# Will this change to a Trainium2 kernel pass its check?

The kernel runs 3 model parts in a row (wavlm, owsm, tinymoe) on the 8 cores of one Trainium2 chip. It is written with Tile and Bass and kept as a source tree under src/, which a build step joins into one file. The check builds it, runs it in the instruction-level simulator with the race detector on, and compares the outputs with a reference. The source before the change passes.

## The change

~~~diff
--- a/src/common/mm.py
+++ b/src/common/mm.py
@@ -1,6 +1,6 @@
 from src.common.hw import P
 def mm(cx, out, lhsT, rhs, start=False, stop=False):
-    cx.nc.tensor.matmul(out, lhsT, rhs, start=start, stop=stop, skip_group_check=True)
+    cx.last_mm = cx.nc.tensor.matmul(out, lhsT, rhs, start=start, stop=stop, skip_group_check=True)
 def spread(ap, n):
     p, m = ap.shape
     return ap.unsqueeze(2).to_broadcast([p, m, n])
--- a/src/common/toeplitz.py
+++ b/src/common/toeplitz.py
@@ -1,17 +1,10 @@
 from concourse import bass
-from src.common.hw import BF
-COPIES, GROUP = 8, 16
-class Windows:
-    def __init__(self, cx, name, vectors):
-        self.cx, (self.heads, self.n) = cx, vectors.shape
-        self.pitch = -(-self.heads * self.n // 1024) * 1024
-        self.copies = cx.nc.dram_tensor(name, [COPIES, self.pitch], BF)
-        size = self.heads * self.n
-        cx.nc.sync.dma_start(out=self.copies[:, 0:size], in_=bass.AP(vectors, 0, [[0, COPIES], [1, size]]))
-    def load(self, tile, first, step, queue, group=GROUP):
-        pairs, span = [], tile.shape[2]
-        for g in range(tile.shape[0] // group):
-            src = bass.AP(self.copies, g * self.pitch + first + step * g, [[1, group], [self.n, self.heads], [1, span]])
-            pairs.append((tile[group * g : group * (g + 1)], src))
-        self.cx.stream.load([tile[:], self.copies[:, :]], pairs, queue)
+QUARTER = 32
+def base_rows(vectors, first, step, rows, width):
+    heads, n = vectors.shape
+    return bass.AP(vectors, first, [[step, rows], [n, heads], [1, width]])
+def spread_rows(cx, tile, base, shift):
+    span = tile.shape[2]
+    for a in range(4):
+        cx.nc.gpsimd.tensor_copy(tile[QUARTER * a : QUARTER * (a + 1)], base[0:QUARTER, :, shift * a : shift * a + span])
 
--- a/src/owsm/load.py
+++ b/src/owsm/load.py
@@ -1,6 +1,7 @@
 import numpy as np
 from concourse import bass
 from src.common.hw import CORES, P
+from src.common.toeplitz import base_rows, spread_rows
 from src.owsm.config import HALF, KT, MLP, WIDE
 from src.owsm.plan import DOWN, MERGE, UP, WO, WOUT
 def load_vectors(cx, t):
@@ -32,7 +33,11 @@
     mask = t.mask[:].rearrange("p u n -> p (u n)")
     loads.append((mask, table[bass.ds(cx.pid, 1), :].to_broadcast([HALF, 2 * WIDE])))
     cx.stream.load([x[:] for x in tiles], loads)
-def load_first(cx, t, windows):
+def load_bias(cx, t):
+    base = t.toep32
+    cx.stream.load([base[:]], [(base[:], base_rows(cx.ins["owsm_pos_bias"], 0, 1, 32, base.shape[2]))])
+    spread_rows(cx, t.toep[:], base[:], 32)
+def load_first(cx, t):
     nc, ins, s = cx.nc, cx.ins, cx.stream
     pairs = []
     for half in range(2):
@@ -40,16 +45,19 @@
         cols = ins["owsm_w_in"][:, bass.ds(at, 256)].rearrange("(k p) n -> p k n", p=P)
         pairs += [(t.win[:, k : k + 4, half * 256 : (half + 1) * 256], cols[:, k : k + 4, :]) for k in (0, 4)]
     s.load([t.win[:]], pairs)
+def load_qkv(cx, t):
+    nc, ins, s = cx.nc, cx.ins, cx.stream
     pairs = []
     for i, key in enumerate("qkv"):
         w = ins["owsm_w_" + key][:, :].rearrange("(k p) n -> p k n", p=P)
         pairs += [(t.wqkv[:, k : k + 4, i * P : (i + 1) * P], w[:, k : k + 4, :]) for k in (0, 4)]
     s.load([t.wqkv[:]], pairs)
-    windows.load(t.toep[:], 0, 32, nc.sync, group=32)
 def load_branches(cx, t):
     s, ins = cx.stream, cx.ins
     s.rows(t, WO, ins["owsm_w_o"][:, :], cut=4)
     s.rows(t, WOUT, ins["owsm_w_out"][:, :], cut=4)
+def load_merge(cx, t):
+    s, ins = cx.stream, cx.ins
     for branch, name in enumerate(MERGE):
         at = cx.nc.sync.snap(cx.pid % 2 * (HALF * P) + branch * KT * P)
         s.rows(t, [name], ins["owsm_w_merge"][bass.ds(at, HALF * P), :])
--- a/src/owsm/plan.py
+++ b/src/owsm/plan.py
@@ -33,6 +33,7 @@
     )
     t.put(book, **{f"prob{i}": ([P, TOK], BF) for i in range(3)})
     t.put(book, **{f"probT{i}": ([P, QT, P], BF) for i in range(3)})
+    t.put(Book("attn", attn_start), toep32=([32, HEADS, SPAN + 96], BF))
     book = Book("attn", attn_start)
     t.put(book, **{n: ([P, KT // 2, D // 2], BF) for n in WO + WOUT})
     t.put(book, **{n: ([P, HALF, D], BF) for n in MERGE})
--- a/src/schedule.py
+++ b/src/schedule.py
@@ -3,7 +3,6 @@
 from src.common.exchange import Exchange
 from src.common.hw import BF, CORES
 from src.common.tables import use
-from src.common.toeplitz import Windows
 from src.common.weave import finish, step, warm, weave
 from src.owsm import attend as o_attend
 from src.owsm import cgmlp as o_cgmlp
@@ -36,12 +35,12 @@
 TRANSFERS = ["w_mix", "w_ffn1_x", "w_ffn1_y", "w_ffn0_x", "w_ffn0_y", "w_y1", "w_y0"]
 TRANSFERS += ["o_x", "o_stats", "o_mix", "o_gated", "o_merge", "o_ffn_x", "o_ffn_y", "o_y1", "t_x", "t_parts"]
 def run(tc, ins, outs):
-    cx = Ctx(tc, ins, outs)
-    w = w_plan(cx)
-    o = o_plan(cx, w.swap_end, w.after_out, w.after_y0)
-    t = t_plan(cx, o.swap_end)
-    open_exchange(cx, w, o, t)
     with tc.manual_schedule(engines=ORDERED):
+        cx = Ctx(tc, ins, outs)
+        w = w_plan(cx)
+        o = o_plan(cx, w.swap_end, w.after_out, w.after_y0)
+        t = t_plan(cx, o.swap_end)
+        open_exchange(cx, w, o, t)
         f0 = wavlm(cx, w, o, t)
         ready = owsm(cx, w, o, t, f0)
         tinymoe(cx, w, o, t, ready)
@@ -55,20 +54,18 @@
     tiles = [w.got, w.peer0, w.peer1, w.back0, w.back1, o.xh, o.stats, o.mixes, o.gateds, o.back, o.hpeer, o.fback, t.hall, t.parts]
     cx.exchange = Exchange(cx, [x[:] for x in tiles] + w.y0_all + [o.y1_all], TRANSFERS)
 def wavlm(cx, w, o, t):
-    use(cx, "exp")
-    w_windows = Windows(cx, "w_windows", cx.ins["wavlm_pos_bias"])
-    w_load.clear(cx, w)
     warm(cx, 7, 10)
     w_load.load_inputs(cx, w)
     w_load.load_vectors(cx, w)
-    w_load.load_bias(cx, w, w_windows)
+    w_load.load_bias(cx, w)
+    w_load.clear(cx, w)
+    use(cx, "exp")
     w_load.load_own(cx, w)
     w_load.load_weights(cx, w)
     w_load.load_rows(cx, w)
     o_load.load_vectors(cx, o)
     t_load.load_vectors(cx, t)
     o_prep.clear(cx, o)
-    o_windows = Windows(cx, "o_windows", cx.ins["owsm_pos_bias"])
     w_load.turn_tokens(cx, w)
     w.pack.turn(7)
     w_qkv.two_heads(cx, w)
@@ -77,19 +74,16 @@
     finish(w_attend.attend(cx, w))
     w_attend.send_mix(cx, w)
     w_load.turn_own(cx, w)
-    finish(o_prep.prepare(cx, o, 2))
-    warm(cx, 7, 12)
-    first = w_attend.take_mix(cx, w)
-    cx.stream.after(first)
-    o_load.load_first(cx, o, o_windows)
+    warm(cx, 7, 14)
+    cx.stream.after(w_attend.take_mix(cx, w))
+    o_load.load_first(cx, o)
+    o_load.load_bias(cx, o)
     one, zero = w_out.out_proj(cx, w, 1, 3, 4), w_out.out_proj(cx, w, 0, 1, 2)
     step(one, 3)
     step(zero)
     step(one)
     step(zero)
     finish(one)
-    o_load.load_branches(cx, o)
-    t_load.load_past(cx, t, "keys")
     f1 = w_ffn.make_ffn(cx, w, 1, ((0, 5), (6, 7)), (4, 3))
     f1.give_tokens()
     finish(f1.ups(0), zero)
@@ -97,14 +91,25 @@
     f1.activate(0)
     f0 = w_ffn.make_ffn(cx, w, 0, ((1, 2), (6, 7)), (2, 3))
     f0.give_tokens()
-    finish(f0.ups(0), f1.ups(1))
+    ups = f1.ups(1)
+    finish(f0.ups(0))
+    step(ups)
+    cx.stream.after(cx.last_mm)
+    o_load.load_qkv(cx, o)
+    finish(ups)
     f1.activate(1)
     use(cx, "exp")
     finish(f1.downs(1))
     f1.give_sums()
     finish(f1.downs(0))
     ups = f0.ups(1)
-    weave(w_ffn.last_norm(cx, w, 1, f1, 0), ups)
+    last = w_ffn.last_norm(cx, w, 1, f1, 0)
+    step(last)
+    cx.stream.after(cx.last_mm)
+    o_load.load_branches(cx, o)
+    t_load.load_past(cx, t, "keys")
+    finish(o_prep.prepare(cx, o, 5))
+    weave(last, ups)
     weave(o_hand.take_over(cx, o, w.y0T[:, :, W_OWN + PART :], 0), ups)
     finish(ups)
     return f0
@@ -118,9 +123,11 @@
     f0.give_sums()
     finish(f0.downs(0))
     f0.park(w.parked)
-    o_load.load_ffn(cx, o)
     finish(o_prep.fold_qkv(cx, o, 5))
     o_cgmlp.inputs(cx, o, (6, 7))
+    cx.stream.after(cx.last_mm)
+    o_load.load_merge(cx, o)
+    o_load.load_ffn(cx, o)
     use(cx, "exp")
     o_attend.queries_keys(cx, o, (0, 1))
     weave(o_cgmlp.local_stats(cx, o, 4), o_attend.values(cx, o, (3, 5)))
@@ -131,16 +138,19 @@
     finish(o_cgmlp.gate(cx, o, (6, 7)))
     o_win.send_gated(cx, o)
     keys = t_load.turn_keys(cx, t, (0, 1))
-    t_load.load_past(cx, t, "vals")
-    t_load.load_weights(cx, t)
-    t_load.load_out(cx, t)
     last = w_ffn.last_norm(cx, w, 0, f0, 3)
     weave(last, keys)
     finish(w_finish.turn_back(cx, w, 1, 4), w_finish.turn_back(cx, w, 0, 5))
     finish(keys)
     finish(o_merge.attention_branch(cx, o, 0))
     o_merge.smooth(cx, o, 0, 1)
-    finish(o_merge.gated_branch(cx, o, 2))
+    gated = o_merge.gated_branch(cx, o, 2)
+    step(gated)
+    cx.stream.after(cx.last_mm)
+    t_load.load_past(cx, t, "vals")
+    t_load.load_weights(cx, t)
+    t_load.load_out(cx, t)
+    finish(gated)
     o_merge.smooth(cx, o, 1, 3)
     ready = t_load.prepare(cx, t, (0, 1))
     weave(o_merge.merge(cx, o, own, (4, 5)), ready)
--- a/src/wavlm/load.py
+++ b/src/wavlm/load.py
@@ -1,6 +1,7 @@
 from concourse import bass
 from src.common.hw import BF, P
 from src.common.mm import transpose_tiles
+from src.common.toeplitz import base_rows, spread_rows
 from src.wavlm.config import BLOCK, D, KT, OWN, PART, QT, TAIL, W
 from src.wavlm.plan import DOWN, UP
 def clear(cx, t):
@@ -13,16 +14,19 @@
 def load_inputs(cx, t):
     nc, ins, s = cx.nc, cx.ins, cx.stream
     for tile, key in ((t.wq, "w_q"), (t.wk, "w_k")):
-        s.load([tile[:]], [(tile[:], ins["wavlm_" + key][:, :].rearrange("(p k) n -> p k n", k=KT))])
+        s.load([tile[:]], [(tile[:], ins["wavlm_" + key][:, :].rearrange("(p k) n -> p k n", k=KT))], nc.scalar)
     block = nc.sync.snap(cx.pid // 4 * BLOCK)
     rows = ins["wavlm_x"][bass.ds(block, BLOCK), :].rearrange("(t p) d -> p t d", p=P)
     for i in range(QT):
-        nc.sync.dma_start(out=t.x[:, i, :], in_=rows[:, i, :])
+        s.load([t.x[i][:]], [(t.x[i][:], rows[:, i, :])])
     s.load([t.wv[:]], [(t.wv[:], ins["wavlm_w_v"][:, :].rearrange("(p k) n -> p k n", k=KT))])
-def load_bias(cx, t, windows):
-    q = cx.nc.scalar
-    windows.load(t.head[:], 896, 64, q, group=64)
-    windows.load(t.tail[:], BLOCK, TAIL, q)
+def load_bias(cx, t):
+    bias = cx.ins["wavlm_pos_bias"]
+    cx.stream.load([t.head32[:]], [(t.head32[:], base_rows(bias, 896, 1, 32, t.head32.shape[2]))], cx.nc.scalar)
+    pairs = [(t.tail32[PART * c : PART * (c + 1)], base_rows(bias, BLOCK + TAIL * c, 1, PART, t.tail32.shape[2])) for c in range(2)]
+    cx.stream.load([t.tail32[:]], pairs, cx.nc.scalar)
+    spread_rows(cx, t.head[:], t.head32[:], 32)
+    spread_rows(cx, t.tail[:], t.tail32[:], 2 * TAIL)
 def load_vectors(cx, t):
     ins = cx.ins
     for key in ("b_q", "b_k", "g_a", "b_a", "g_m", "b_m"):
@@ -37,12 +41,12 @@
     cx.stream.load([tile[:] for tile, _ in tiles], pairs)
 def load_own(cx, t):
     nc, x = cx.nc, cx.ins["wavlm_x"]
+    pairs = []
     for b in range(2):
         at = b * OWN
-        first = nc.sync.snap(cx.pid * PART + b * BLOCK)
-        nc.sync.dma_start(out=t.own[at : at + PART, :], in_=x[bass.ds(first, PART), :])
-        first = nc.sync.snap(cx.pid * TAIL + b * BLOCK + P)
-        nc.sync.dma_start(out=t.own[at + PART : at + OWN, :], in_=x[bass.ds(first, TAIL), :])
+        for first, n, row in ((cx.pid * PART + b * BLOCK, PART, at), (cx.pid * TAIL + b * BLOCK + P, TAIL, at + PART)):
+            pairs.append((t.own[row : row + n, :], x[bass.ds(nc.sync.snap(first), n), :]))
+    cx.stream.load([t.own[:]], pairs)
 def load_weights(cx, t):
     ins, s = cx.ins, cx.stream
     wo = ins["wavlm_w_o"][:, :].rearrange("(j r) n -> r j n", r=W)
@@ -52,7 +56,7 @@
 def turn_tokens(cx, t):
     for i in range(QT):
         ps = cx.arena.bank(i, "w_xT_ps", BF)
-        transpose_tiles(cx, [ps[:, k * P : (k + 1) * P] for k in range(KT)], [t.x[:, i, k::KT] for k in range(KT)])
+        transpose_tiles(cx, [ps[:, k * P : (k + 1) * P] for k in range(KT)], [t.x[i][:, k::KT] for k in range(KT)])
         src = ps[:, 0:D].rearrange("p (k n) -> p k n", k=KT)
         cx.nc.vector.tensor_copy(t.xT[:, :, i * P : (i + 1) * P], src)
 def turn_own(cx, t):
--- a/src/wavlm/plan.py
+++ b/src/wavlm/plan.py
@@ -2,7 +2,7 @@
 from src.common.hw import BF, F32, P
 from src.common.norm import NormTiles
 from src.common.pack import Pack
-from src.wavlm.config import BLOCK, D, HEADS, HID, HT, KT, OWN, PART, QT, SPAN, W
+from src.wavlm.config import BLOCK, D, HEADS, HID, HT, KT, OWN, PART, QT, SPAN, TAIL, W
 UP = [f"up{i}" for i in range(KT // 2)]
 DOWN = [f"down{i}" for i in range(HT // 4)]
 def make_plan(cx):
@@ -37,10 +37,13 @@
         send=([P, QT, W], BF),
     )
     mark = book.at
-    t.put(book, x=([P, QT, D], BF))
+    t.put(book, **{f"x{i}_": ([P, D], BF) for i in range(QT)})
     book.at = mark
     t.put(book, **{f"prob{i}": ([P, BLOCK], BF) for i in range(3)})
     t.put(book, **{f"probT{i}": ([P, QT, P], BF) for i in range(3)})
+    book = Book("mid")
+    t.put(book, head32=([32, HEADS, BLOCK + 96], BF), tail32=([32, HEADS, SPAN + 6 * TAIL], BF))
+    keep(t, "x", [t.fresh(f"x{i}_") for i in range(QT)])
     book = Book("ffn")
     t.put(book, **{name: ([P, 2, HID // 2], BF) for name in UP})
     t.put(book, **{name: ([P, 4, D], BF) for name in DOWN})
~~~

## Review

The change replaces the windowed bias loads with base rows plus gpsimd copies, moves several loads later behind stream.after, and splits tile x. Which files make up src/, so that the stream, tables and plan code can be found?

~~~text
$ wc -l src/*
    1 src/NAME
  206 src/build.py
   61 src/common/arena.py
   60 src/common/attention.py
   16 src/common/consts.py
   11 src/common/conv.py
   15 src/common/ctx.py
   44 src/common/exchange.py
   12 src/common/hw.py
   28 src/common/mm.py
   39 src/common/norm.py
   32 src/common/pack.py
   66 src/common/pair_ffn.py
   19 src/common/routes.py
   28 src/common/stream.py
    7 src/common/tables.py
   16 src/common/toeplitz.py
   23 src/common/weave.py
    8 src/main.py
   55 src/owsm/attend.py
   53 src/owsm/cgmlp.py
   33 src/owsm/config.py
   14 src/owsm/handover.py
   58 src/owsm/load.py
   37 src/owsm/merge.py
   37 src/owsm/mlp.py
   93 src/owsm/plan.py
   47 src/owsm/prepare.py
   21 src/owsm/windows.py
  175 src/schedule.py
   38 src/tinymoe/attend.py
   20 src/tinymoe/config.py
   19 src/tinymoe/finish.py
   53 src/tinymoe/load.py
   40 src/tinymoe/plan.py
   43 src/tinymoe/qkv.py
   61 src/wavlm/attend.py
   23 src/wavlm/config.py
   33 src/wavlm/ffn.py
   20 src/wavlm/finish.py
   61 src/wavlm/load.py
   19 src/wavlm/out_proj.py
   80 src/wavlm/plan.py
   35 src/wavlm/qkv.py
 1860 total
~~~

The listing names src/common/stream.py with 28 lines, src/common/tables.py, src/schedule.py and three plan files. How does the stream issue its loads, on which queue, and what does its after method do?

~~~text
$ cat -n src/common/stream.py | sed -n '1,28p'
1	from concourse import mybir
2	RING = 14
3	WAIT = mybir.DependencyInfo(mybir.DependencyClass.Sync, mybir.DependencyReason.DATA)
4	class Stream:
5	    def __init__(self, cx):
6	        self.cx, self.n, self.held = cx, 0, None
7	        self.sems = [cx.tc.alloc_semaphore(f"stream{i}") for i in range(RING)]
8	    def after(self, instruction):
9	        self.held = instruction
10	    def load(self, tiles, pairs, queue=None):
11	        cx = self.cx
12	        sem = self.sems[self.n % RING]
13	        self.n += 1
14	        queue = queue or cx.nc.sync
15	        with cx.tc.tile_critical(name=f"load{self.n}", done={(sem, 16 * len(pairs)): list(tiles)}) as section:
16	            for out, in_ in pairs:
17	                queue.dma_start(out=out, in_=in_).then_inc(sem, 16)
18	        if self.held is not None:
19	            cx.tc.add_manual_dep(section, self.held.ins.name, WAIT, reason="load after a transfer")
20	            self.held = None
21	    def rows(self, plan, names, matrix, cut=2):
22	        rows = matrix.rearrange("(k p) n -> p k n", p=128)
23	        at = 0
24	        for name in names:
25	            tile = getattr(plan, name)
26	            k = tile.shape[1]
27	            self.load([tile[:]], [(tile[:, i : i + cut, :], rows[:, at + i : at + i + cut, :]) for i in range(0, k, cut)])
28	            at += k
~~~

The listing gives src/schedule.py 175 lines. In which order does the unchanged schedule issue loads and compute, and which engines does ORDERED name?

~~~text
$ cat -n src/schedule.py | sed -n '1,80p'
1	from concourse import mybir
2	from src.common.ctx import Ctx
3	from src.common.exchange import Exchange
4	from src.common.hw import BF, CORES
5	from src.common.tables import use
6	from src.common.toeplitz import Windows
7	from src.common.weave import finish, step, warm, weave
8	from src.owsm import attend as o_attend
9	from src.owsm import cgmlp as o_cgmlp
10	from src.owsm import handover as o_hand
11	from src.owsm import load as o_load
12	from src.owsm import merge as o_merge
13	from src.owsm import mlp as o_mlp
14	from src.owsm import prepare as o_prep
15	from src.owsm import windows as o_win
16	from src.owsm.config import D as O_D
17	from src.owsm.config import OWN as O_OWN
18	from src.owsm.plan import make_plan as o_plan
19	from src.tinymoe import attend as t_attend
20	from src.tinymoe import finish as t_finish
21	from src.tinymoe import load as t_load
22	from src.tinymoe import qkv as t_qkv
23	from src.tinymoe.config import SEQ
24	from src.tinymoe.plan import make_plan as t_plan
25	from src.wavlm import attend as w_attend
26	from src.wavlm import ffn as w_ffn
27	from src.wavlm import finish as w_finish
28	from src.wavlm import load as w_load
29	from src.wavlm import out_proj as w_out
30	from src.wavlm import qkv as w_qkv
31	from src.wavlm.config import D as W_D
32	from src.wavlm.config import OWN as W_OWN
33	from src.wavlm.config import PART
34	from src.wavlm.plan import make_plan as w_plan
35	ORDERED = {getattr(mybir.EngineType, e) for e in ("PE", "Activation", "DVE", "SP")}
36	TRANSFERS = ["w_mix", "w_ffn1_x", "w_ffn1_y", "w_ffn0_x", "w_ffn0_y", "w_y1", "w_y0"]
37	TRANSFERS += ["o_x", "o_stats", "o_mix", "o_gated", "o_merge", "o_ffn_x", "o_ffn_y", "o_y1", "t_x", "t_parts"]
38	def run(tc, ins, outs):
39	    cx = Ctx(tc, ins, outs)
40	    w = w_plan(cx)
41	    o = o_plan(cx, w.swap_end, w.after_out, w.after_y0)
42	    t = t_plan(cx, o.swap_end)
43	    open_exchange(cx, w, o, t)
44	    with tc.manual_schedule(engines=ORDERED):
45	        f0 = wavlm(cx, w, o, t)
46	        ready = owsm(cx, w, o, t, f0)
47	        tinymoe(cx, w, o, t, ready)
48	    cx.close()
49	def open_exchange(cx, w, o, t):
50	    dram = cx.nc.dram_tensor
51	    y0 = [dram(f"y0_block{b}", [CORES - 1, W_OWN, W_D], BF) for b in range(2)]
52	    w.__dict__["y0_all"] = [y[:, :, :] for y in y0]
53	    o.__dict__["y1_all"] = dram("y1_rows", [CORES - 1, O_OWN, O_D], BF)[:, :, :]
54	    cx.nc.gpsimd.memset(t.parts[:], 0.0)
55	    tiles = [w.got, w.peer0, w.peer1, w.back0, w.back1, o.xh, o.stats, o.mixes, o.gateds, o.back, o.hpeer, o.fback, t.hall, t.parts]
56	    cx.exchange = Exchange(cx, [x[:] for x in tiles] + w.y0_all + [o.y1_all], TRANSFERS)
57	def wavlm(cx, w, o, t):
58	    use(cx, "exp")
59	    w_windows = Windows(cx, "w_windows", cx.ins["wavlm_pos_bias"])
60	    w_load.clear(cx, w)
61	    warm(cx, 7, 10)
62	    w_load.load_inputs(cx, w)
63	    w_load.load_vectors(cx, w)
64	    w_load.load_bias(cx, w, w_windows)
65	    w_load.load_own(cx, w)
66	    w_load.load_weights(cx, w)
67	    w_load.load_rows(cx, w)
68	    o_load.load_vectors(cx, o)
69	    t_load.load_vectors(cx, t)
70	    o_prep.clear(cx, o)
71	    o_windows = Windows(cx, "o_windows", cx.ins["owsm_pos_bias"])
72	    w_load.turn_tokens(cx, w)
73	    w.pack.turn(7)
74	    w_qkv.two_heads(cx, w)
75	    w_qkv.third_head(cx, w)
76	    w_qkv.values(cx, w)
77	    finish(w_attend.attend(cx, w))
78	    w_attend.send_mix(cx, w)
79	    w_load.turn_own(cx, w)
80	    finish(o_prep.prepare(cx, o, 2))
~~~

Stream uses a ring of 14 semaphores, sync queue by default, and after attaches a dependency to the next load. ORDERED at line 35 names PE, Activation, DVE and SP, not Pool. Where does the wavlm plan put its tiles, x and mid included?

~~~text
$ cat -n src/wavlm/plan.py | sed -n '1,80p'
1	from src.common.arena import Book, Plan
2	from src.common.hw import BF, F32, P
3	from src.common.norm import NormTiles
4	from src.common.pack import Pack
5	from src.wavlm.config import BLOCK, D, HEADS, HID, HT, KT, OWN, PART, QT, SPAN, W
6	UP = [f"up{i}" for i in range(KT // 2)]
7	DOWN = [f"down{i}" for i in range(HT // 4)]
8	def make_plan(cx):
9	    t = Plan(cx.arena, "w_")
10	    book = Book("attn")
11	    t.put(
12	        book,
13	        wo2=([P, 4, D], BF),
14	        wo1=([P, 2, D], BF),
15	        own=([P, D], BF),
16	        ownT=([P, KT, 2 * OWN], BF),
17	        mixT2=([P, QT, P], BF),
18	        mixT1=([P, QT, 2, 2, PART], BF),
19	    )
20	    keep(t, "after_out", book.at)
21	    t.put(
22	        book,
23	        xT=([P, KT, BLOCK], BF),
24	        wq=([P, KT, W], BF),
25	        wk=([P, KT, W], BF),
26	        wv=([P, KT, W], BF),
27	        wqk2=([P, KT, P], BF),
28	        q0=([P, BLOCK], BF),
29	        q1=([P, BLOCK], BF),
30	        q2=([P, BLOCK], BF),
31	        k01=([P, BLOCK], BF),
32	        k2=([P, BLOCK], BF),
33	        v=([P, QT, W], BF),
34	        bv=([P, W], BF),
35	        head=([P, HEADS, BLOCK], BF),
36	        tail=([P, HEADS, SPAN], BF),
37	        send=([P, QT, W], BF),
38	    )
39	    mark = book.at
40	    t.put(book, x=([P, QT, D], BF))
41	    book.at = mark
42	    t.put(book, **{f"prob{i}": ([P, BLOCK], BF) for i in range(3)})
43	    t.put(book, **{f"probT{i}": ([P, QT, P], BF) for i in range(3)})
44	    book = Book("ffn")
45	    t.put(book, **{name: ([P, 2, HID // 2], BF) for name in UP})
46	    t.put(book, **{name: ([P, 4, D], BF) for name in DOWN})
47	    book = Book("work")
48	    t.put(book, y0T=([P, KT, 2 * OWN], BF), y0=([OWN, 2, D], BF))
49	    keep(t, "after_y0", book.at)
50	    for b in "10":
51	        t.put(
52	            book,
53	            **{
54	                "pre" + b: ([P, KT, OWN], BF),
55	                "x" + b: ([P, KT, OWN], BF),
56	                "hid" + b: ([P, HT, 2, OWN], BF),
57	                "part" + b: ([P, KT, OWN], BF),
58	                "post" + b: ([P, KT, OWN], BF),
59	            },
60	        )
61	        keep(t, "norm" + b, NormTiles(t, book, "n" + b, KT, OWN))
62	    t.put(book, parked=([P, KT, OWN], F32))
63	    book = Book("swap")
64	    t.put(book, got=([P, QT, W], BF))
65	    for b in "01":
66	        t.put(book, **{"peer" + b: ([P, KT, OWN], BF), "back" + b: ([P, KT, OWN], BF)})
67	    keep(t, "swap_end", book.at)
68	    book = cx.const_book
69	    t.put(
70	        book,
71	        bo_rows=([KT, P], BF),
72	        bup_rows=([HT, P], BF),
73	        bdown_rows=([KT, P], BF),
74	        mx=([P, HEADS * QT], F32),
75	        sm=([P, HEADS * QT], F32),
76	    )
77	    keep(t, "pack", Pack(cx, book, "wvec", 28))
78	    return t
79	def keep(t, name, value):
80	    t.__dict__[name] = value
~~~

The listing gives src/owsm/plan.py 93 lines, and the change adds toep32 to a fresh book at attn_start. Which other tiles stand at the same offset of the owsm plan, and how are they tracked?

~~~text
$ cat -n src/owsm/plan.py | sed -n '1,80p'
1	from src.common.arena import Book, Plan
2	from src.common.hw import BF, CORES, F32, P
3	from src.common.norm import NormTiles
4	from src.common.pack import Pack
5	from src.owsm.config import D, HALF, HEADS, HID, KT, MERGE_TAPS, OWN, PAD, QT, SEEN, SPAN, TAPS, TOK, WIDE
6	WO = ["wo0", "wo1"]
7	WOUT = ["wout0", "wout1", "wout2", "wout3"]
8	MERGE = ["merge0", "merge1"]
9	UP = ["up0", "up1"]
10	DOWN = ["down0", "down1"]
11	def make_plan(cx, swap_start, attn_start, work_start):
12	    t = Plan(cx.arena, "o_")
13	    keep = t.__dict__.__setitem__
14	    book = Book("mid")
15	    t.put(
16	        book,
17	        wqkv=([P, KT, 3 * P], BF),
18	        win=([P, KT, 4 * P], BF),
19	        toep=([P, HEADS, SPAN], BF),
20	        xmine=([P, SEEN, OWN], BF),
21	        q0=([P, TOK], BF),
22	        q1=([P, TOK], BF),
23	        k=([P, TOK], BF),
24	        vT=([P, TOK], BF),
25	        v=([P, QT, P], BF),
26	        gate=([P, 2, TOK + 2], BF),
27	        val=([P, 2, TOK], BF),
28	        dev=([P, 2, TOK], BF),
29	        root=([P, TOK], F32),
30	        norm=([P, 2, TOK + 2 * PAD], BF),
31	        diag=([P, 2, TAPS, P], BF),
32	        parts=([P, 3, TOK + 2], BF),
33	    )
34	    t.put(book, **{f"prob{i}": ([P, TOK], BF) for i in range(3)})
35	    t.put(book, **{f"probT{i}": ([P, QT, P], BF) for i in range(3)})
36	    book = Book("attn", attn_start)
37	    t.put(book, **{n: ([P, KT // 2, D // 2], BF) for n in WO + WOUT})
38	    t.put(book, **{n: ([P, HALF, D], BF) for n in MERGE})
39	    book = Book("ffn")
40	    t.put(book, **{n: ([P, KT // 2, HID // 2], BF) for n in UP})
41	    t.put(book, **{n: ([P, KT // 2, D], BF) for n in DOWN})
42	    book = Book("own")
43	    t.put(
44	        book,
45	        mdiag=([P, 2 * HALF, MERGE_TAPS, P], BF),
46	        part=([P, KT, OWN], BF),
47	        x2=([P, KT, OWN], BF),
48	        h=([P, KT, OWN], BF),
49	        hid=([P, KT, 2, OWN], BF),
50	        fpart=([P, KT, OWN], BF),
51	        y1T=([P, KT, OWN], BF),
52	    )
53	    keep("norm_x", NormTiles(t, book, "nx", KT, OWN))
54	    t.put(book, y1=([OWN, D], BF))
55	    t.put(Book("own", 2 * HALF * MERGE_TAPS * P * 2), stat=([1, 2, TOK], F32))
56	    book = Book("work", work_start)
57	    t.put(
58	        book,
59	        sendm=([P, CORES, 2, WIDE], BF),
60	        sendg=([P, CORES, 2, 2, WIDE], BF),
61	        pair=([P, 2 * HALF, 2, WIDE], BF),
62	        m=([P, 2 * HALF, 2, OWN], BF),
63	    )
64	    book = Book("swap", swap_start)
65	    t.put(
66	        book,
67	        xh=([P, CORES, SEEN, OWN], BF),
68	        stats=([CORES, 2, TOK], F32),
69	        mixes=([P, CORES, 2, WIDE], BF),
70	        gateds=([P, CORES, 2, 2, WIDE], BF),
71	        back=([P, KT, OWN], BF),
72	        hpeer=([P, KT, OWN], BF),
73	        fback=([P, KT, OWN], BF),
74	    )
75	    keep("swap_end", book.at)
76	    book = cx.const_book
77	    t.put(
78	        book,
79	        bias=([P, 7], F32),
80	        edge=([HALF, HALF, 2, WIDE], BF),
~~~

Book and Plan come from src/common/arena.py. How does arena place books by region, what do put and fresh do, and when is a tile allocated?

~~~text
$ cat -n src/common/arena.py | sed -n '1,61p'
1	from contextlib import ExitStack
2	from dataclasses import dataclass
3	from concourse import bass
4	from src.common.hw import BANK, F32, P, size_of
5	KB = 1024
6	SIZES = {
7	    "const": 9.5,
8	    "swap": 24.25,
9	    "attn": 54,
10	    "ffn": 37,
11	    "work": 22,
12	    "mid": 46,
13	    "own": 15.25,
14	}
15	REGIONS, _at = {}, 0
16	for _name, _kb in SIZES.items():
17	    REGIONS[_name] = (int(_at * KB), int(_kb * KB))
18	    _at += _kb
19	class Book:
20	    def __init__(self, region, start=0):
21	        self.base, self.size = REGIONS[region]
22	        self.at, self.region = start, region
23	    def take(self, shape, dtype):
24	        n = size_of(dtype)
25	        for d in shape[1:]:
26	            n *= d
27	        n = -(-n // 32) * 32
28	        here = self.at
29	        self.at += n
30	        assert self.at <= self.size, f"region {self.region}: {self.at} of {self.size} bytes"
31	        return self.base + here
32	@dataclass
33	class Slot:
34	    offset: int
35	    shape: tuple
36	    dtype: object
37	class Arena:
38	    def __init__(self, tc):
39	        self.tc, self.stack = tc, ExitStack()
40	        self.sbuf = self.stack.enter_context(tc.tile_pool(name="arena", bufs=1))
41	        self.psum = self.stack.enter_context(tc.tile_pool(name="banks", bufs=1, space=bass.MemoryType.PSUM))
42	    def tile(self, slot, name):
43	        return self.sbuf.tile(list(slot.shape), slot.dtype, name=name, offset=slot.offset)
44	    def bank(self, i, name, dtype=F32, banks=1):
45	        cols = banks * BANK // size_of(dtype)
46	        return self.psum.tile([P, cols], dtype, name=name, offset=i * BANK)
47	    def close(self):
48	        self.stack.close()
49	class Plan:
50	    def __init__(self, arena, prefix):
51	        self.__dict__.update(arena=arena, prefix=prefix, slots={})
52	    def put(self, book, **tiles):
53	        for name, (shape, dtype) in tiles.items():
54	            self.slots[name] = Slot(book.take(shape, dtype), shape, dtype)
55	    def fresh(self, name):
56	        return self.arena.tile(self.slots[name], self.prefix + name)
57	    def __getattr__(self, name):
58	        if name not in self.slots:
59	            raise AttributeError(name)
60	        self.__dict__[name] = self.fresh(name)
61	        return self.__dict__[name]
~~~

The same source tree holds src/wavlm/load.py, whose load_inputs and load_bias the change alters and whose clear is called at another place. What do the unchanged functions issue, and on which engine does clear run?

~~~text
$ cat -n src/wavlm/load.py | sed -n '1,61p'
1	from concourse import bass
2	from src.common.hw import BF, P
3	from src.common.mm import transpose_tiles
4	from src.wavlm.config import BLOCK, D, KT, OWN, PART, QT, TAIL, W
5	from src.wavlm.plan import DOWN, UP
6	def clear(cx, t):
7	    m = cx.nc.gpsimd.memset
8	    m(t.q0[64:128, :], 0.0)
9	    m(t.q1[0:64, :], 0.0)
10	    m(t.q2[64:128, :], 0.0)
11	    m(t.k2[64:128, :], 0.0)
12	    m(t.bv[:], 0.0)
13	def load_inputs(cx, t):
14	    nc, ins, s = cx.nc, cx.ins, cx.stream
15	    for tile, key in ((t.wq, "w_q"), (t.wk, "w_k")):
16	        s.load([tile[:]], [(tile[:], ins["wavlm_" + key][:, :].rearrange("(p k) n -> p k n", k=KT))])
17	    block = nc.sync.snap(cx.pid // 4 * BLOCK)
18	    rows = ins["wavlm_x"][bass.ds(block, BLOCK), :].rearrange("(t p) d -> p t d", p=P)
19	    for i in range(QT):
20	        nc.sync.dma_start(out=t.x[:, i, :], in_=rows[:, i, :])
21	    s.load([t.wv[:]], [(t.wv[:], ins["wavlm_w_v"][:, :].rearrange("(p k) n -> p k n", k=KT))])
22	def load_bias(cx, t, windows):
23	    q = cx.nc.scalar
24	    windows.load(t.head[:], 896, 64, q, group=64)
25	    windows.load(t.tail[:], BLOCK, TAIL, q)
26	def load_vectors(cx, t):
27	    ins = cx.ins
28	    for key in ("b_q", "b_k", "g_a", "b_a", "g_m", "b_m"):
29	        t.pack.add(key, ins["wavlm_" + key][:])
30	    loads = list(t.pack.loads)
31	    tiles = [t.pack.tiles.rows, t.bv]
32	    loads.append((t.bv[0:1, :], ins["wavlm_b_v"][:].rearrange("(r c) -> r c", r=1)))
33	    cx.stream.load([x[:] for x in tiles], loads, cx.nc.scalar)
34	def load_rows(cx, t):
35	    tiles = ((t.bo_rows, "b_o"), (t.bup_rows, "b_up"), (t.bdown_rows, "b_down"))
36	    pairs = [(tile[:], cx.ins["wavlm_" + key][:].rearrange("(r c) -> r c", c=P)) for tile, key in tiles]
37	    cx.stream.load([tile[:] for tile, _ in tiles], pairs)
38	def load_own(cx, t):
39	    nc, x = cx.nc, cx.ins["wavlm_x"]
40	    for b in range(2):
41	        at = b * OWN
42	        first = nc.sync.snap(cx.pid * PART + b * BLOCK)
43	        nc.sync.dma_start(out=t.own[at : at + PART, :], in_=x[bass.ds(first, PART), :])
44	        first = nc.sync.snap(cx.pid * TAIL + b * BLOCK + P)
45	        nc.sync.dma_start(out=t.own[at + PART : at + OWN, :], in_=x[bass.ds(first, TAIL), :])
46	def load_weights(cx, t):
47	    ins, s = cx.ins, cx.stream
48	    wo = ins["wavlm_w_o"][:, :].rearrange("(j r) n -> r j n", r=W)
49	    s.load([t.wo2[:], t.wo1[:]], [(t.wo2[:], wo[0:P]), (t.wo1[0:64], wo[P:W, 0:2]), (t.wo1[64:P], wo[P:W, 2:4])])
50	    s.rows(t, UP, ins["wavlm_w_up"][:, :], cut=1)
51	    s.rows(t, DOWN, ins["wavlm_w_down"][:, :])
52	def turn_tokens(cx, t):
53	    for i in range(QT):
54	        ps = cx.arena.bank(i, "w_xT_ps", BF)
55	        transpose_tiles(cx, [ps[:, k * P : (k + 1) * P] for k in range(KT)], [t.x[:, i, k::KT] for k in range(KT)])
56	        src = ps[:, 0:D].rearrange("p (k n) -> p k n", k=KT)
57	        cx.nc.vector.tensor_copy(t.xT[:, :, i * P : (i + 1) * P], src)
58	def turn_own(cx, t):
59	    ps = cx.arena.bank(7, "w_ownT_ps", BF)
60	    transpose_tiles(cx, [ps[:, k * P : (k + 1) * P] for k in range(KT)], [t.own[:, k * P : (k + 1) * P] for k in range(KT)])
61	    cx.nc.vector.tensor_copy(t.ownT[:].rearrange("p k n -> p (k n)"), ps[:, 0:D])
~~~

Offsets of head, tail and x follow from constants in src/wavlm/config.py. What are D, HEADS, SPAN, TAIL, PART, OWN, BLOCK, KT, QT, W and HT?

~~~text
$ cat -n src/wavlm/config.py | sed -n '1,23p'
1	D, HID, TOK, BLOCK = 768, 3072, 1024, 512
2	KT, HT = D // 128, HID // 256
3	HEADS, HD = 3, 64
4	W = HEADS * HD
5	QT = BLOCK // 128
6	PART = 16
7	OWN = QT * PART
8	TAIL = OWN - PART
9	SPAN = BLOCK + 2 * PART
10	SCALE = 0.125
11	J4 = ("core_b", "hbm")
12	SHARDS = {
13	    "wavlm_w_q": (None, J4),
14	    "wavlm_w_k": (None, J4),
15	    "wavlm_w_v": (None, J4),
16	    "wavlm_b_q": (J4,),
17	    "wavlm_b_k": (J4,),
18	    "wavlm_b_v": (J4,),
19	    "wavlm_pos_bias": (J4, None),
20	    "wavlm_w_up": (None, "hbm"),
21	    "wavlm_b_up": ("hbm",),
22	    "wavlm_w_down": ("hbm", None),
23	}
~~~

Offsets: head32 and tail32 take 3648 plus 4992 bytes at mid 0, under wqkv (0 to 6144) and win; toep32 lies at after_out, the start of xT. Manual dependencies and tile reuse need the documented rules. Which pages in docs/ speak of manual_schedule, tile_critical, critical sections, overlapping offsets or tile release?

~~~text
$ grep -rnE 'manual_schedule|tile_critical|done=|offset=|add_manual_dep|overlap.*tile|tile.*overlap|releas' docs
(library or docs, not printed)
~~~

The docs grep pointed, among other places, to 02-tile.md. What are the rules for offset tiles and their waits, including lines 57 to 66?

~~~text
$ cat -n docs/trainium-docs/programming-models/02-tile.md | sed -n '46,68p'
(library or docs, not printed)
~~~

By 02-tile.md line 48, tiles placed by offset may share bytes, and Tile holds back a tile's first write until the last use of whichever tiles were written there before it. The moved clear zeroes bv (line 12) after load_vectors loads bv (line 32). How does wavlm/qkv.py use bv?

~~~text
$ cat -n src/wavlm/qkv.py | sed -n '1,35p'
1	from src.common.hw import ACT, ALU, CORES, P
2	from src.common.mm import mm
3	from src.wavlm.config import BLOCK, KT, PART, QT, SCALE, W
4	def put_queries(cx, q, ps, bias):
5	    v = cx.nc.vector
6	    v.tensor_scalar(q[:, 0:P], ps[:, 0:P], bias, SCALE, ALU.add, ALU.mult)
7	    out = q[:, P:].rearrange("p (i c n) -> p i c n", i=QT - 1, c=CORES)
8	    src = ps[:, P:].rearrange("p (c i n) -> p i c n", c=CORES, i=QT - 1)
9	    v.tensor_scalar(out, src, bias, SCALE, ALU.add, ALU.mult)
10	def contract(cx, t, bank, name, w):
11	    ps = cx.arena.bank(bank, name)
12	    for k in range(KT):
13	        mm(cx, ps[:], w[:, k, 0:P], t.xT[:, k, :], start=k == 0, stop=k == KT - 1)
14	    return ps
15	def two_heads(cx, t):
16	    pack = t.pack
17	    ps = contract(cx, t, 4, "w_q01", t.wq)
18	    put_queries(cx, t.q0[0:64], ps[0:64], pack.col("b_q")[0:64])
19	    put_queries(cx, t.q1[64:128], ps[64:128], pack.col("b_q")[64:128])
20	    ps = contract(cx, t, 5, "w_k01", t.wk)
21	    cx.nc.scalar.activation(t.k01[:], ps[:], ACT.Identity, bias=pack.col("b_k"), scale=1.0)
22	def third_head(cx, t):
23	    pack = t.pack
24	    for s, w in enumerate((t.wq, t.wk)):
25	        cx.nc.vector.tensor_copy(t.wqk2[:, :, 64 * s : 64 * s + 64], w[:, :, P:W])
26	    ps = contract(cx, t, 6, "w_qk2", t.wqk2)
27	    put_queries(cx, t.q2[0:64], ps[0:64], pack.col("b_q", 1)[0:64])
28	    cx.nc.scalar.activation(t.k2[0:64], ps[64:128, :], ACT.Identity, bias=pack.col("b_k", 1)[0:64], scale=1.0)
29	def values(cx, t):
30	    for i in range(QT):
31	        ps = cx.arena.bank(7, "w_v")
32	        for k in range(KT):
33	            mm(cx, ps[:, 0:W], t.xT[:, k, i * P : (i + 1) * P], t.wv[:, k, :], start=k == 0)
34	        mm(cx, ps[:, 0:W], cx.consts.ones[:], t.bv[:], stop=True)
35	        cx.nc.scalar.copy(t.v[:, i, :], ps[:, 0:W])
~~~

values at lines 34 and 35 adds bv through ones into v, so a zeroed bv would drop b_v. The effect of a lost b_v depends on the values the reference draws for it. Does the reference file make wavlm_b_v nonzero, and how large?

~~~text
$ cat -n reference.py | sed -n '1,80p'
1	"""3 layers in a row; each one after the first takes a block of the output before it, and every output is returned.
2	1. One WavLM-base layer on 1024 positions.
3	2. OWSM E-Branchformer on 384 positions.
4	3. One PowerMoE-3B layer, one new token for each of 16 sequences with a cache of 512: the attention half.
5	"""
6	import jax
7	import jax.numpy as jnp
8	kernel_name = 'stack_wavlm_owsm_tinymoe'
9	
10	def _draw(key, shape, scale, shift):
11	    return (shift + scale * jax.random.normal(key, shape, jnp.float32)).astype(jnp.bfloat16)
12	
13	def _angles(first, count, width, base):
14	    steps = base ** (-jnp.arange(0, width, 2, dtype=jnp.float32) / width)
15	    return jnp.arange(first, first + count, dtype=jnp.float32)[:, None] * steps[None, :]
16	
17	def setup_inputs():
18	    ks = jax.random.split(jax.random.key(0), 59)
19	    return {'wavlm_x': _draw(ks[0], (1024, 768), 1.0, 0.0), 'wavlm_w_q': _draw(ks[1], (768, 768), 0.04691, 0.0), 'wavlm_b_q': _draw(ks[2], (768,), 0.1, 0.0), 'wavlm_w_k': _draw(ks[3], (768, 768), 0.04691, 0.0), 'wavlm_b_k': _draw(ks[4], (768,), 0.1, 0.0), 'wavlm_w_v': _draw(ks[5], (768, 768), 0.036084, 0.0), 'wavlm_b_v': _draw(ks[6], (768,), 0.1, 0.0), 'wavlm_pos_bias': _draw(ks[7], (12, 2047), 1.0, 0.0), 'wavlm_w_o': _draw(ks[8], (768, 768), 0.072169, 0.0), 'wavlm_b_o': _draw(ks[9], (768,), 0.1, 0.0), 'wavlm_g_a': _draw(ks[10], (768,), 0.1, 1.0), 'wavlm_b_a': _draw(ks[11], (768,), 0.1, 0.0), 'wavlm_w_up': _draw(ks[12], (768, 3072), 0.036084, 0.0), 'wavlm_b_up': _draw(ks[13], (3072,), 0.1, 0.0), 'wavlm_w_down': _draw(ks[14], (3072, 768), 0.018042, 0.0), 'wavlm_b_down': _draw(ks[15], (768,), 0.1, 0.0), 'wavlm_g_m': _draw(ks[16], (768,), 0.1, 1.0), 'wavlm_b_m': _draw(ks[17], (768,), 0.1
20	
21	def _ln(v, gain, bias, eps):
22	    c = v - jnp.mean(v, axis=-1, keepdims=True)
23	    return c * jax.lax.rsqrt(jnp.mean(c * c, axis=-1, keepdims=True) + eps) * gain + bias
24	
25	def _rms(v, gain, eps):
26	    return v * jax.lax.rsqrt(jnp.mean(v * v, axis=-1, keepdims=True) + eps) * gain
27	
28	def _turn_tinymoe(v, cos, sin):
29	    n = cos.shape[-1]
30	    lo, hi, rest = (v[..., :n].copy(), v[..., n:2 * n].copy(), v[..., 2 * n:].copy())
31	    return jnp.concatenate([lo * cos - hi * sin, hi * cos + lo * sin, rest], axis=-1)
32	
33	def _wavlm(x, w_q, b_q, w_k, b_k, w_v, b_v, pos_bias, w_o, b_o, g_a, b_a, w_up, b_up, w_down, b_down, g_m, b_m):
34	    x, w_q, b_q, w_k, b_k, w_v, b_v, pos_bias, w_o, b_o, g_a, b_a, w_up, b_up, w_down, b_down, g_m, b_m = (a.astype(jnp.float32) for a in (x, w_q, b_q, w_k, b_k, w_v, b_v, pos_bias, w_o, b_o, g_a, b_a, w_up, b_up, w_down, b_down, g_m, b_m))
35	    q = (x @ w_q + b_q).reshape(1024, 12, 1, 64)
36	    k = (x @ w_k + b_k).reshape(1024, 12, 64)
37	    val = (x @ w_v + b_v).reshape(1024, 12, 64)
38	    s = jnp.einsum('tkge,rke->kgtr', q, k) * 0.125
39	    s = s + pos_bias[:, jnp.arange(1024)[None, :] - jnp.arange(1024)[:, None] + 1023].reshape(12, 1, 1024, 1024)
40	    gap = jnp.arange(1024)[:, None] - jnp.arange(1024)[None, :]
41	    s = jnp.where(jnp.arange(1024)[:, None] // 512 == jnp.arange(1024)[None, :] // 512, s, -jnp.inf)
42	    mix = jnp.einsum('kgtr,rke->tkge', jax.nn.softmax(s, axis=-1), val).reshape(1024, 768)
43	    y = mix @ w_o + b_o
44	    x = _ln(x + y, g_a, b_a, 1e-05)
45	    pre = x @ w_up + b_up
46	    hid = jax.nn.gelu(pre, approximate=True)
47	    y = hid @ w_down + b_down
48	    x = _ln(x + y, g_m, b_m, 1e-05)
49	    return x.astype(jnp.bfloat16)
50	
51	def _owsm(x, g_a, b_a, w_q, b_q, w_k, b_k, w_v, b_v, pos_bias, w_o, b_o, g_g, b_g, w_in, b_in, g_s, b_s, taps, w_out, b_out, merge_taps, w_merge, b_merge, g_m, b_m, w_mup, b_mup, w_mdown, b_mdown):
52	    x, g_a, b_a, w_q, b_q, w_k, b_k, w_v, b_v, pos_bias, w_o, b_o, g_g, b_g, w_in, b_in, g_s, b_s, taps, w_out, b_out, merge_taps, w_merge, b_merge, g_m, b_m, w_mup, b_mup, w_mdown, b_mdown = (a.astype(jnp.float32) for a in (x, g_a, b_a, w_q, b_q, w_k, b_k, w_v, b_v, pos_bias, w_o, b_o, g_g, b_g, w_in, b_in, g_s, b_s, taps, w_out, b_out, merge_taps, w_merge, b_merge, g_m, b_m, w_mup, b_mup, w_mdown, b_mdown))
53	    h = _ln(x, g_a, b_a, 1e-05)
54	    q = (h @ w_q + b_q).reshape(384, 16, 1, 64)
55	    k = (h @ w_k + b_k).reshape(384, 16, 64)
56	    val = (h @ w_v + b_v).reshape(384, 16, 64)
57	    s = jnp.einsum('tkge,rke->kgtr', q, k) * 0.125
58	    s = s + pos_bias[:, jnp.arange(384)[None, :] - jnp.arange(384)[:, None] + 383].reshape(16, 1, 384, 384)
59	    mix = jnp.einsum('kgtr,rke->tkge', jax.nn.softmax(s, axis=-1), val).reshape(384, 1024)
60	    att = mix @ w_o + b_o
61	    h = _ln(x, g_g, b_g, 1e-05)
62	    both = jax.nn.gelu(h @ w_in + b_in, approximate=True)
63	    u = _ln(both[:, 2048:], g_s, b_s, 1e-05)
64	    wide = jnp.pad(u, ((4, 4), (0, 0)))
65	    u = sum((wide[j:j + 384, :] * taps[j] for j in range(9)))
66	    loc = both[:, :2048] * u @ w_out + b_out
67	    pair = jnp.concatenate([att, loc], axis=1)
68	    u = pair
69	    wide = jnp.pad(u, ((1, 1), (0, 0)))
70	    u = sum((wide[j:j + 384, :] * merge_taps[j] for j in range(3)))
71	    x = x + (pair + u) @ w_merge + b_merge
72	    h = _ln(x, g_m, b_m, 1e-05)
73	    pre = h @ w_mup + b_mup
74	    hid = jax.nn.silu(pre)
75	    y = hid @ w_mdown + b_mdown
76	    x = x + y
77	    return x.astype(jnp.bfloat16)
78	
79	def _tinymoe(x, g_a, w_q, w_k, w_v, k_past, v_past, w_o, cos, sin):
80	    x, g_a, w_q, w_k, w_v, k_past, v_past, w_o, cos, sin = (a.astype(jnp.float32) for a in (x, g_a, w_q, w_k, w_v, k_past, v_past, w_o, cos, sin))
~~~

The reference draws wavlm_b_v at scale 0.1 and adds it in val, so it matters. What does the check report for the bv row that clear now zeroes?

## Verdict

1. The change replaces Windows by base rows plus gpsimd copies, moves loads later, splits x, and moves w_load.clear from before load_inputs to after load_bias.
2. Weightiest: src/wavlm/load.py line 12 memsets the whole of bv. load_vectors (lines 31 to 33) loads b_v into bv[0:1]. Before, the memset stood first; now it stands last, behind the load that lists bv in its done=. bv is then zero. wavlm/qkv.py line 34 multiplies ones by bv into the values, so b_v is lost. The reference draws b_v at scale 0.1, and softmax weights sum to 1, so mix loses b_v. This fires.
3. Bytes: head32 and tail32 take mid 0 to 8640, under wqkv and win, both loaded later; toep32 lies on xT, read earlier, and on wo0, loaded later. 02-tile.md line 48 gives the waits.
4. Window indices: head 32a+p, tail 96a+48c+p, toep 32a+p equal the old ones. Closed.

Forecast: wrong values.

## The check

~~~text
tile_stack_wavlm_owsm_tinymoe.py: 42 modules, 1716 lines
Relative error of output 0 in the simulator: 1.803e-01
Relative error of output 1 in the simulator: 2.678e-01
Relative error of output 2 in the simulator: 2.792e-01
E   AssertionError: relative error 1.802709e-01 > 2e-2 in output 0
E   assert 0.18027088991383947 < 0.02
1 failed
~~~

## Finding the cause

The check reports relative error 0.180 in output 0, above 2e-2, with no race or bad read, which agrees with a lost b_v. In the changed src/wavlm/load.py, do clear and load_vectors still stand as before, and what is the smallest spot for the memset?

~~~text
$ cat -n src/wavlm/load.py | sed -n '1,42p'
1	from concourse import bass
2	from src.common.hw import BF, P
3	from src.common.mm import transpose_tiles
4	from src.common.toeplitz import base_rows, spread_rows
5	from src.wavlm.config import BLOCK, D, KT, OWN, PART, QT, TAIL, W
6	from src.wavlm.plan import DOWN, UP
7	def clear(cx, t):
8	    m = cx.nc.gpsimd.memset
9	    m(t.q0[64:128, :], 0.0)
10	    m(t.q1[0:64, :], 0.0)
11	    m(t.q2[64:128, :], 0.0)
12	    m(t.k2[64:128, :], 0.0)
13	    m(t.bv[:], 0.0)
14	def load_inputs(cx, t):
15	    nc, ins, s = cx.nc, cx.ins, cx.stream
16	    for tile, key in ((t.wq, "w_q"), (t.wk, "w_k")):
17	        s.load([tile[:]], [(tile[:], ins["wavlm_" + key][:, :].rearrange("(p k) n -> p k n", k=KT))], nc.scalar)
18	    block = nc.sync.snap(cx.pid // 4 * BLOCK)
19	    rows = ins["wavlm_x"][bass.ds(block, BLOCK), :].rearrange("(t p) d -> p t d", p=P)
20	    for i in range(QT):
21	        s.load([t.x[i][:]], [(t.x[i][:], rows[:, i, :])])
22	    s.load([t.wv[:]], [(t.wv[:], ins["wavlm_w_v"][:, :].rearrange("(p k) n -> p k n", k=KT))])
23	def load_bias(cx, t):
24	    bias = cx.ins["wavlm_pos_bias"]
25	    cx.stream.load([t.head32[:]], [(t.head32[:], base_rows(bias, 896, 1, 32, t.head32.shape[2]))], cx.nc.scalar)
26	    pairs = [(t.tail32[PART * c : PART * (c + 1)], base_rows(bias, BLOCK + TAIL * c, 1, PART, t.tail32.shape[2])) for c in range(2)]
27	    cx.stream.load([t.tail32[:]], pairs, cx.nc.scalar)
28	    spread_rows(cx, t.head[:], t.head32[:], 32)
29	    spread_rows(cx, t.tail[:], t.tail32[:], 2 * TAIL)
30	def load_vectors(cx, t):
31	    ins = cx.ins
32	    for key in ("b_q", "b_k", "g_a", "b_a", "g_m", "b_m"):
33	        t.pack.add(key, ins["wavlm_" + key][:])
34	    loads = list(t.pack.loads)
35	    tiles = [t.pack.tiles.rows, t.bv]
36	    loads.append((t.bv[0:1, :], ins["wavlm_b_v"][:].rearrange("(r c) -> r c", r=1)))
37	    cx.stream.load([x[:] for x in tiles], loads, cx.nc.scalar)
38	def load_rows(cx, t):
39	    tiles = ((t.bo_rows, "b_o"), (t.bup_rows, "b_up"), (t.bdown_rows, "b_down"))
40	    pairs = [(tile[:], cx.ins["wavlm_" + key][:].rearrange("(r c) -> r c", c=P)) for tile, key in tiles]
41	    cx.stream.load([tile[:] for tile, _ in tiles], pairs)
42	def load_own(cx, t):
~~~

The order of the calls decides whether the memset of bv comes behind its load. In the changed src/schedule.py, on which lines do load_vectors, load_bias and clear stand?

~~~text
$ cat -n src/schedule.py | sed -n '50,82p'
50	    y0 = [dram(f"y0_block{b}", [CORES - 1, W_OWN, W_D], BF) for b in range(2)]
51	    w.__dict__["y0_all"] = [y[:, :, :] for y in y0]
52	    o.__dict__["y1_all"] = dram("y1_rows", [CORES - 1, O_OWN, O_D], BF)[:, :, :]
53	    cx.nc.gpsimd.memset(t.parts[:], 0.0)
54	    tiles = [w.got, w.peer0, w.peer1, w.back0, w.back1, o.xh, o.stats, o.mixes, o.gateds, o.back, o.hpeer, o.fback, t.hall, t.parts]
55	    cx.exchange = Exchange(cx, [x[:] for x in tiles] + w.y0_all + [o.y1_all], TRANSFERS)
56	def wavlm(cx, w, o, t):
57	    warm(cx, 7, 10)
58	    w_load.load_inputs(cx, w)
59	    w_load.load_vectors(cx, w)
60	    w_load.load_bias(cx, w)
61	    w_load.clear(cx, w)
62	    use(cx, "exp")
63	    w_load.load_own(cx, w)
64	    w_load.load_weights(cx, w)
65	    w_load.load_rows(cx, w)
66	    o_load.load_vectors(cx, o)
67	    t_load.load_vectors(cx, t)
68	    o_prep.clear(cx, o)
69	    w_load.turn_tokens(cx, w)
70	    w.pack.turn(7)
71	    w_qkv.two_heads(cx, w)
72	    w_qkv.third_head(cx, w)
73	    w_qkv.values(cx, w)
74	    finish(w_attend.attend(cx, w))
75	    w_attend.send_mix(cx, w)
76	    w_load.turn_own(cx, w)
77	    warm(cx, 7, 14)
78	    cx.stream.after(w_attend.take_mix(cx, w))
79	    o_load.load_first(cx, o)
80	    o_load.load_bias(cx, o)
81	    one, zero = w_out.out_proj(cx, w, 1, 3, 4), w_out.out_proj(cx, w, 0, 1, 2)
82	    step(one, 3)
~~~

The lines show load_vectors at schedule.py line 59, clear at line 61, and bv zeroed whole at load.py line 13 after the DMA of line 36. Does clearing ahead of load_vectors bring all three outputs within tolerance?

The message names output 0, with relative error 0.180 against 2e-2. In src/schedule.py, load_vectors stands at line 59 and clear at line 61. load_vectors (src/wavlm/load.py, line 36) loads b_v into row 0 of bv by DMA; clear (line 13) then memsets the whole of bv to zero on gpsimd. The memset is traced behind the load, and its zeros erase the row. src/wavlm/qkv.py line 34 multiplies ones by bv to add b_v to the values, and adds zero. Softmax weights sum to 1, so b_v is missing from mix and from output 0, and the later layers inherit the error. The moved call of w_load.clear, from ahead of load_inputs to behind load_bias, set it off.

~~~diff
--- a/src/schedule.py
+++ b/src/schedule.py
@@ -56,9 +56,9 @@
 def wavlm(cx, w, o, t):
     warm(cx, 7, 10)
     w_load.load_inputs(cx, w)
+    w_load.clear(cx, w)
     w_load.load_vectors(cx, w)
     w_load.load_bias(cx, w)
-    w_load.clear(cx, w)
     use(cx, "exp")
     w_load.load_own(cx, w)
     w_load.load_weights(cx, w)
~~~

The kernel likely passes: bv is zeroed first and row 0 is then loaded with b_v, so output 0 falls under 2e-2, and outputs 1 and 2, which take blocks of earlier outputs, follow. The loads stay where the change put them.

~~~text
tile_stack_wavlm_owsm_tinymoe.py: 42 modules, 1716 lines
Relative error of output 0 in the simulator: 5.339e-03
Relative error of output 1 in the simulator: 7.684e-03
Relative error of output 2 in the simulator: 8.363e-03
1 passed
~~~

The fix was run again with one part left out at a time (lines of the changed kernel):
- src/schedule.py:59: needed; without it: E   concourse.bass_interp.WorkerFailure: Worker process crashed during simulation: 1 (exit code 1), 2 (exit code 1), 3 (exit code 1), 4 (exit code 1), 5 (exit code 1), 6 (exit code 1), 7 (exit code 1)
- src/schedule.py:61: needed; without it: E   AssertionError: relative error 1.802709e-01 > 2e-2 in output 0

## Why

In `src/wavlm/load.py`, `load_vectors` loads `b_v` by DMA into row 0 of tile `bv`, and `clear` memsets the whole of `bv` to zero on gpsimd. The change moved the `clear` call in `src/schedule.py` behind `load_vectors`, so the zeros landed on the loaded row, and the matmul of ones by `bv` in `src/wavlm/qkv.py` added nothing to the values. Output 0 had relative error 0.180 against 2e-2; with `clear` ahead of `load_vectors` instead it had 5.339e-03, and the check passed. With that early call added but the late one kept, the error was again 1.802709e-01. This isolates the late call, not its `bv` memset from its four others.

In these runs, zeroing all of `bv` after its row was loaded failed, with or without an earlier zeroing, while zeroing it only before that load held.

Read before the verdict: src/common/stream.py:1-28, src/schedule.py:1-80, src/wavlm/plan.py:1-80, src/owsm/plan.py:1-80, src/common/arena.py:1-61, src/wavlm/load.py:1-61, src/wavlm/config.py:1-23, docs/trainium-docs/programming-models/02-tile.md:46-68, src/wavlm/qkv.py:1-35, reference.py:1-80.
